# Will this change to a Trainium2 kernel pass its check?

The kernel runs 3 model parts in a row (beit, qwen317, starcoder3) on the 8 cores of one Trainium2 chip. It is written with Tile and Bass and kept as a source tree under src/, which a build step joins into one file. The check builds it, runs it in the instruction-level simulator with the race detector on, and compares the outputs with a reference. The source before the change passes.

## The change

~~~diff
--- a/src/beit/attn.py
+++ b/src/beit/attn.py
@@ -9,7 +9,7 @@
     return (s["a_pa"], (u + 1) // 4) if u % 4 == 3 else (s["a_pd"], u + 1 - (u + 1) // 4)
 def pe(k):
     nc, s, p, pT, v = k.nc.tensor, k.sem, k.sb("b_p"), k.sb("b_pT"), k.sb("b_v")
-    clock.spin(k, 3, 6)
+    clock.spin(k, 3, 3)
     nc.wait_ge(s["l_z"], 2)
     nc.wait_ge(s["l_qe"], 3 * TILES)
     nc.wait_ge(s["l_ve"], TILES)
--- a/src/beit/ln1.py
+++ b/src/beit/ln1.py
@@ -1,13 +1,13 @@
 from src.beit import fold, load
 from src.beit.config import FT, TILES
-from src.common import clock, consts, stream
+from src.common import clock, stream
 from src.common.counts import ROOT_LN1, STAT_LN1
 from src.common.kit import ACT, ADD, MUL, SUB
 SEMS = ("l_z", "l_st", "l_hn", "l_tr", "l_ev", "l_qk", "l_v", "l_qe", "l_ve")
 def dve(k):
     nc, s = k.nc.vector, k.sem
     x, bn, mv = k.sb("b_x"), k.sb("b_bn"), k.sb("b_mv")
-    for i in range(TILES + 4):
+    for i in range(TILES + 3):
         if i < TILES:
             stream.landed(k, nc, load.X[i])
             for c in range(2):
@@ -19,15 +19,12 @@
             normalize(k, 0)
         if 2 <= i <= TILES:
             normalize(k, i - 1)
+        if i == 2:
+            fold.bias_dve(k)
         if i == 3:
-            fold.bias_dve(k)
-        if i == 4:
             fold.value_dve(k)
-        if i == TILES + 3:
-            consts.vecs_dve(k, 1)
-            consts.vecs_dve(k, 2)
-        if i >= 4:
-            n = i - 4
+        if i >= 3:
+            n = i - 3
             nc.wait_ge(s["l_v"], n + 1)
             if n == 0:
                 nc.wait_ge(s["w_d"], 5)
@@ -48,12 +45,12 @@
         if i < TILES:
             nc.wait_ge(s["stat"], STAT_LN1 + i + 1)
             nc.activation(k.sb("b_rs")[:, i : i + 1], k.sb("b_mv")[:, i, 1:2], ACT.Sqrt, bias=k.sb("eps6")[:]).then_inc(s["root"], 1)
+        if i != 1 and i <= TILES:
+            n = max(i - 1, 0)
+            nc.wait_ge(s["l_tr"], n + 1)
+            nc.activation(hT[:, :, n * 128 : (n + 1) * 128], k.bank_bf(n % 2).rearrange("p (j t) -> p j t", j=FT), ACT.Copy).then_inc(s["l_ev"], 1)
         if i == 0:
             fold.scale_act(k)
-        if 2 <= i <= TILES + 1:
-            n = i - 2
-            nc.wait_ge(s["l_tr"], n + 1)
-            nc.activation(hT[:, :, n * 128 : (n + 1) * 128], k.bank_bf(n % 2).rearrange("p (j t) -> p j t", j=FT), ACT.Copy).then_inc(s["l_ev"], 1)
         if i >= 3:
             n = i - 3
             ps, at = k.bank(4 + n % 2), slice(n * 128, (n + 1) * 128)
@@ -77,13 +74,8 @@
         if i == 0:
             fold.bias_pe(k)
             clock.spin(k, 2, 4)
-        if i == 3:
+        if i == 2:
             fold.value_pe(k)
-        if i == TILES:
-            nc.wait_ge(s["w_d"], 5)
-            consts.pe(k, 1)
-            consts.pe(k, 2)
-            clock.spin(k, 3, 4)
         if i >= 1:
             n = i - 1
             if n == 0:
--- a/src/beit/load.py
+++ b/src/beit/load.py
@@ -2,15 +2,20 @@
 from src.beit.config import ORDER, SLOT, TILES
 from src.common.consts import VECS, column
 from src.common.kit import ADD, MUL
-WQKV, BV, SMALL, TOEP, WO, WUP, WDOWN, END = 1, 8, 9, 16, 17, 19, 20, 21
-X = (0, 4, 5, 6, 7)
+WQKV, BV, TOEP, WO, WUP, SMALL, WDOWN, END = 2, 8, 9, 10, 12, 13, 20, 21
+X = (0, 1, 5, 6, 7)
 SEMS = ("b_pre", "b_ga")
 def first_loads(k):
     x, wq = k.ins["beit_x"], k.sb("b_wqkv")
     tiles = [(k.sb("b_x")[:, i, :], x[i * 128 : (i + 1) * 128, :], None) for i in range(TILES)]
     weights = [(wq[:, n, :, :], by_eight(k.ins[f"beit_w_{name}"][:, :]), None) for n, name in enumerate(("q", "k", "v"))]
-    out = tiles[:1] + weights + tiles[1:]
+    out = tiles[:2] + weights + tiles[2:]
     out.append((k.sb("b_bv")[:], k.ins["beit_b_v"][:].partition_broadcast(128), None))
+    bias = k.ins["beit_pos_bias"]
+    out.append((k.sb("b_toep")[:], bass.AP(bias[:, :].tensor, 0, [[1, 128], [1279, 2], [1, 1152]]), None))
+    wo = rows(k, "beit_w_o")
+    out += [(k.sb("b_wo")[:, j : j + 4, :], wo[:, j : j + 4, :], None) for j in (0, 4)]
+    out.append((k.sb("b_wup")[:], rows(k, "beit_w_up"), None))
     assert len(out) == SMALL
     return out
 def loads(k, pid):
@@ -19,11 +24,6 @@
     for i in ORDER:
         a = SLOT[i]
         out.append((k.sb("b_xown")[a * 16 : (a + 1) * 16, :], x[bass.ds(pid * 16 + i * 128, 16), :], None))
-    bias = k.ins["beit_pos_bias"]
-    out.append((k.sb("b_toep")[:], bass.AP(bias[:, :].tensor, 0, [[1, 128], [1279, 2], [1, 1152]]), None))
-    wo = rows(k, "beit_w_o")
-    out += [(k.sb("b_wo")[:, j : j + 4, :], wo[:, j : j + 4, :], None) for j in (0, 4)]
-    out.append((k.sb("b_wup")[:], rows(k, "beit_w_up"), None))
     out.append((k.sb("b_wdown")[:], rows(k, "beit_w_down"), (("l_qe", 3 * TILES), ("l_ve", TILES))))
     assert len(out) == END - SMALL
     return out
--- a/src/common/counts.py
+++ b/src/common/counts.py
@@ -1,4 +1,4 @@
-SEMS = ("root", "flip", "stat", "sent", "first_sent", "end1", "end2", "end3", "end4", "end5")
+SEMS = ("root", "flip", "stat", "sent", "first_sent", "end2", "end3", "end4", "end5")
 ROOT_LN1, ROOT_LN2, ROOT_QIN, ROOT_QK, ROOT_QMLP, ROOT_STAR = 0, 5, 6, 8, 10, 12
 STAT_LN1, STAT_LN2, STAT_QMLP, STAT_STAR = 0, 5, 6, 8
 
--- a/src/main.py
+++ b/src/main.py
@@ -48,21 +48,20 @@
         k.y0_all = nc.dram_tensor("y0_all", [640, 1024], BF)
         k.y1_all = nc.dram_tensor("y1_all", [256, 2048], BF)
         k.sem = sems.take(tc, LOCAL, REMOTE)
-        used = [n for n in plan.tensors if n not in (*second.FIRST_USED, *third.FIRST_USED, *fourth.FIRST_USED)]
-        end1, end2, end3, end4, end5 = (k.sem[f"end{n}"] for n in (1, 2, 3, 4, 5))
-        with tc.tile_critical(name="attention", done={(end1, 1): k.memory(used)}):
+        used = [n for n in plan.tensors if n not in (*third.FIRST_USED, *fourth.FIRST_USED)]
+        end2, end3, end4, end5 = (k.sem[f"end{n}"] for n in (2, 3, 4, 5))
+        with tc.tile_critical(name="layers", done={(end2, 1): k.memory(used), (end2, 2): [k.y0_all[:, :], k.y1_all[:, :]]}):
             first.sp(k)
+            second.sp(k)
             first.pe(k)
+            second.pe(k)
             first.act(k)
+            second.act(k)
             first.dve(k)
+            second.dve(k)
             first.pool(k)
+            second.pool(k)
         rank = nc.partition_id([mybir.EngineType.SP, mybir.EngineType.Activation])
-        with tc.tile_critical(name="hidden", done={(end2, 1): k.memory(second.USED), (end2, 2): [k.y0_all[:, :], k.y1_all[:, :]]}):
-            second.sp(k)
-            second.pe(k)
-            second.act(k)
-            second.dve(k)
-            second.pool(k)
         with tc.If(rank == 0):
             nc.sync.dma_start(out=outs[0][:, :], in_=k.y0_all[:, :], max_dma_last_dim=1024)
             nc.sync.dma_start(out=outs[1][:, :], in_=k.y1_all[:, :], max_dma_last_dim=1024)
--- a/src/qwen/load.py
+++ b/src/qwen/load.py
@@ -1,23 +1,23 @@
 from src.beit.load import END as BEIT_END, rows
 from src.common.kit import MUL
 WQ = BEIT_END
-WGU = WQ + 1
+WKV = WQ + 1
+WGU = WKV + 2
 WO = WGU + 4
-WKV = WO + 1
-WGU2 = WKV + 2
+WGU2 = WO + 1
 WDOWN = WGU2 + 2
 END = WDOWN + 6
 GATE_UP = (WGU, WGU + 1, WGU + 2, WGU + 3, WGU2, WGU2 + 1)
-SEMS = ("q_small_in",)
+SEMS = ("q_small_in", "q_gain")
 def loads(k):
     mixed, normed, handed, joined = (("a_in", 80),), (("h_in1", 16),), (("y_in1", 16), ("ss_in1", 16)), (("h2_in0", 16),)
     def projection(name, lo, n, credits):
         return k.sb("q_wqkv")[:, :, lo : lo + n], rows(k, f"qwen317_w_{name}"), credits
     def gate_up(c, n, credits):
         return k.sb("q_wgu")[:, c, :, n * 256 : (n + 1) * 256], rows(k, f"qwen317_w_{('gate', 'up')[n]}")[:, :, c * 256 : (c + 1) * 256], credits
-    out = [projection("q", 0, 256, None), gate_up(0, 0, None), gate_up(0, 1, None), gate_up(1, 0, mixed), gate_up(1, 1, mixed),
-           (k.sb("q_wo")[:], rows(k, "qwen317_w_o"), normed), projection("k", 256, 128, normed), projection("v", 384, 128, normed),
-           gate_up(2, 0, handed), gate_up(2, 1, handed)]
+    out = [projection("q", 0, 256, None), projection("k", 256, 128, None), projection("v", 384, 128, None), gate_up(0, 0, None),
+           gate_up(0, 1, mixed), gate_up(1, 0, mixed), gate_up(1, 1, mixed), (k.sb("q_wo")[:], rows(k, "qwen317_w_o"), mixed),
+           gate_up(2, 0, normed), gate_up(2, 1, normed)]
     down = rows(k, "qwen317_w_down")
     out += [(k.sb("q_wdown")[:, m, :], down[:, m, :], handed if m < 3 else joined) for m in range(6)]
     assert len(out) == END - WQ
@@ -27,11 +27,17 @@
     for n, name in enumerate(("cos", "sin")):
         k.nc.sync.dma_start(out=k.sb("q_cs")[:, :, n, :], in_=k.ins[f"qwen317_{name}"][:, :].rearrange("(a p) c -> p a c", p=128)).then_inc(s, 16)
     for n, name in enumerate(("qn", "kn")):
-        k.nc.sync.dma_start(out=k.sb("q_gn")[:, n, :], in_=k.ins[f"qwen317_g_{name}"][:].partition_broadcast(128)).then_inc(s, 16)
+        k.nc.sync.dma_start(out=k.sb("q_gnrow")[0:1, n * 128 : (n + 1) * 128], in_=k.ins[f"qwen317_g_{name}"][:].unsqueeze(0)).then_inc(s, 16)
+def gains_pe(k):
+    k.nc.tensor.wait_ge(k.sem["q_small_in"], 64)
+    k.nc.tensor.matmul(k.bank(1)[:, 0:256], k.sb("ones")[0:1, :], k.sb("q_gnrow")[0:1, :], start=True, stop=True).then_inc(k.sem["q_gain"], 1)
+def gains_dve(k):
+    k.nc.vector.wait_ge(k.sem["q_gain"], 1)
+    k.nc.vector.tensor_copy(k.sb("q_gn")[:].rearrange("p n c -> p (n c)"), k.bank(1)[:, 0:256]).then_inc(k.sem["q_gain"], 1)
 def tables_pool(k):
     nc, cs, gn, tab = k.nc.gpsimd, k.sb("q_cs"), k.sb("q_gn"), k.sb("q_tab")
     nc.wait_ge(k.sem["o_d"], 13)
-    nc.wait_ge(k.sem["q_small_in"], 64)
+    nc.wait_ge(k.sem["q_gain"], 2)
     for t in range(4):
         half = slice(0, 64) if t in (0, 3) else slice(64, 128)
         for n, heads in enumerate((slice(0, 2), slice(2, 3))):
--- a/src/qwen/plan.py
+++ b/src/qwen/plan.py
@@ -13,6 +13,7 @@
     assert end <= ACTS + 40_960
     attn3, end = stack(ACTS + 45_568, ("b_hg", (128, 2, 256), BF), ("q_mixT", (128, 2, 2, 128), BF))
     attn4, end = stack(ACTS + 49_152, ("q_tab", (128, 2, 4, 3, 64), F32))
+    gains, _ = stack(ACTS + 56_064, ("q_gnrow", (1, 256), BF))
     recv, end = stack(W1 + 35_328, ("q_recv_o", (128, 2, 2048), BF))
     assert end == W2
     recv2, _ = stack(W2, ("q_recv", (128, 2, 2048), BF))
@@ -25,5 +26,5 @@
                       *mlp.ROWS, ("r_sq", (128, 2, 256), F32), ("r_g", (128, 2, 384), F32), ("r_tok", (128, 2, 64), F32), ("r_rs", (128, 2, 16), F32),
                       ("s_mom", (128, 2, 48), F32), ("s_h", (128, 2, 384), BF))
     assert end <= ACTS + 58_880, end - ACTS
-    return weights + early + attn + attn2 + attn3 + attn4 + recv + recv2 + wide + turned + inputs + tok + part + acts
+    return weights + early + attn + attn2 + attn3 + attn4 + gains + recv + recv2 + wide + turned + inputs + tok + part + acts
 
--- a/src/sections/first.py
+++ b/src/sections/first.py
@@ -17,6 +17,9 @@
     clock.spin(k, 2, 3)
     b_ln1.pe(k)
     b_attn.pe(k)
+    consts.pe(k, 1)
+    consts.pe(k, 2)
+    q_load.gains_pe(k)
     b_oproj.pe(k)
     b_mlp.up_pe(k)
     for a in range(5):
@@ -77,9 +80,12 @@
     consts.dve(k)
     b_ln1.zeros_dve(k)
     b_ln1.dve(k)
+    b_attn.dve(k)
+    consts.vecs_dve(k, 1)
+    consts.vecs_dve(k, 2)
     consts.dve_late(k)
     b_load.small_dve(k)
-    b_attn.dve(k)
+    q_load.gains_dve(k)
     b_oproj.dve(k)
     for a in range(5):
         b_mlp.down_dve(k, a)
@@ -111,8 +117,8 @@
 def pool(k):
     consts.pool(k)
     b_fold.scale_pool(k)
+    b_attn.pool(k)
     b_oproj.residual_pool(k)
-    b_attn.pool(k)
     b_oproj.pool(k)
     q_load.tables_pool(k)
     for a in range(5):
@@ -130,10 +136,7 @@
     stream.issue(k, b_load.first_loads(k), 0)
     consts.loads(k, k.nc.sync, 1)
     consts.loads(k, k.nc.sync, 2)
+    q_load.small_sp(k)
     stream.issue(k, b_load.loads(k, k.nc.sync.partition_id()), b_load.SMALL)
-    q_load.small_sp(k)
     stream.issue(k, q_load.loads(k), b_load.END, b_load.END)
-    for name, count in (("x_o", 8), ("t_a", 9), ("x_d", 3), ("x_ed", 4), ("x_ea", 4), ("h2_in0", 16)):
-        k.nc.sync.wait_ge(k.sem[name], count)
-    k.nc.sync.nop().then_inc(k.sem["end1"], 1)
 
--- a/src/sections/second.py
+++ b/src/sections/second.py
@@ -6,9 +6,6 @@
 from src.star import mlp as s_mlp
 from src.star import norm as s_norm
 Q, S = q_mlp.M, s_mlp.M
-FIRST_USED = ("q_hx0", "q_hx1", "m_tok", "s_hx0", "s_hx1", "s_bup", "q_recv", "q_y1T", "q_y1", "m_hid", "m_silu", "s_mom", "s_t", "s_h", "s_h_all", "s_wup", "s_wdown", "s_bd", "s_res", "s_part", "s_recv", "s_xa", "s_xb", "s_xr")
-USED = (*FIRST_USED, "b_y0", "ident", "pick", "ones", "ones32", "twos32", "eps5", "eps6", "warm", "vecs2", "b_y0T", "q_recv_o", "q_h2T", "q_h2_all", "q_wgu", "q_wdown", "q_part", "q_x1T",
-        "r_sq", "r_g", "r_tok", "r_rs")
 def pe(k):
     q_mlp.up_pe(k, 0, lambda: q_oproj.sum_pe(k, 1))
     q_oproj.square_pe(k, 1)
~~~

## Review

The change moves loads, constants, bank use and section borders. Which files does src/ hold?

~~~text
$ wc -l src/*
    1 src/NAME
   82 src/beit/attn.py
    6 src/beit/config.py
   56 src/beit/fold.py
  102 src/beit/ln1.py
   41 src/beit/load.py
   62 src/beit/mlp.py
   97 src/beit/oproj.py
   25 src/beit/plan.py
   75 src/beit/tail.py
  206 src/build.py
   24 src/common/arena.py
    4 src/common/clock.py
   61 src/common/consts.py
    3 src/common/counts.py
   27 src/common/exchange.py
   22 src/common/kit.py
    5 src/common/layout.py
   81 src/common/mlp.py
   12 src/common/rows.py
    5 src/common/sems.py
   15 src/common/stream.py
   81 src/main.py
   83 src/qwen/attn.py
    3 src/qwen/config.py
   41 src/qwen/load.py
   34 src/qwen/mlp.py
   72 src/qwen/oproj.py
   28 src/qwen/plan.py
   70 src/qwen/qkv.py
  138 src/sections/first.py
   14 src/sections/fourth.py
  111 src/sections/second.py
   30 src/sections/third.py
    3 src/star/config.py
   25 src/star/load.py
   57 src/star/mlp.py
   91 src/star/norm.py
   16 src/star/plan.py
 1909 total
~~~

The change shifts the turns of ln1. What do the loops of src/beit/ln1.py wait on?

~~~text
$ cat -n src/beit/ln1.py | sed -n '1,80p'
1	from src.beit import fold, load
2	from src.beit.config import FT, TILES
3	from src.common import clock, consts, stream
4	from src.common.counts import ROOT_LN1, STAT_LN1
5	from src.common.kit import ACT, ADD, MUL, SUB
6	SEMS = ("l_z", "l_st", "l_hn", "l_tr", "l_ev", "l_qk", "l_v", "l_qe", "l_ve")
7	def dve(k):
8	    nc, s = k.nc.vector, k.sem
9	    x, bn, mv = k.sb("b_x"), k.sb("b_bn"), k.sb("b_mv")
10	    for i in range(TILES + 4):
11	        if i < TILES:
12	            stream.landed(k, nc, load.X[i])
13	            for c in range(2):
14	                nc.bn_stats(out=bn[:, i, c, :], in_=x[:, i, c * 512 : (c + 1) * 512]).then_inc(s["l_st"], 1)
15	            nc.wait_ge(s["l_st"], 2 * i + 2)
16	            nc.bn_aggr(out=mv[:, i, :], in_=bn[:, i, :, :]).then_inc(s["stat"], 1)
17	        if i == 0:
18	            fold.first_dve(k)
19	            normalize(k, 0)
20	        if 2 <= i <= TILES:
21	            normalize(k, i - 1)
22	        if i == 3:
23	            fold.bias_dve(k)
24	        if i == 4:
25	            fold.value_dve(k)
26	        if i == TILES + 3:
27	            consts.vecs_dve(k, 1)
28	            consts.vecs_dve(k, 2)
29	        if i >= 4:
30	            n = i - 4
31	            nc.wait_ge(s["l_v"], n + 1)
32	            if n == 0:
33	                nc.wait_ge(s["w_d"], 5)
34	            nc.tensor_tensor(k.sb("b_v")[:, n, :], k.bank(6 + n % 2)[:, 0:128], k.sb("b_bvb")[:], ADD).then_inc(s["l_ve"], 1)
35	def normalize(k, n):
36	    nc, s, rs = k.nc.vector, k.sem, k.sb("b_rs")[:, n : n + 1]
37	    nc.wait_ge(s["root"], ROOT_LN1 + n + 1)
38	    nc.reciprocal(rs, rs).then_inc(s["flip"], 1)
39	    nc.wait_ge(s["flip"], ROOT_LN1 + n + 1)
40	    nc.tensor_scalar(k.sb("b_h")[:, n, :], k.sb("b_x")[:, n, :], k.sb("b_mv")[:, n, 0:1], rs, SUB, MUL).then_inc(s["l_hn"], 1)
41	def zeros_dve(k):
42	    for head in range(2):
43	        other = slice(64 - head * 64, 128 - head * 64)
44	        k.nc.vector.memset(k.sb("b_qT")[other, head, :], 0.0).then_inc(k.sem["l_z"], 1)
45	def act(k):
46	    nc, s, hT = k.nc.scalar, k.sem, k.sb("b_hT")
47	    for i in range(TILES + 3):
48	        if i < TILES:
49	            nc.wait_ge(s["stat"], STAT_LN1 + i + 1)
50	            nc.activation(k.sb("b_rs")[:, i : i + 1], k.sb("b_mv")[:, i, 1:2], ACT.Sqrt, bias=k.sb("eps6")[:]).then_inc(s["root"], 1)
51	        if i == 0:
52	            fold.scale_act(k)
53	        if 2 <= i <= TILES + 1:
54	            n = i - 2
55	            nc.wait_ge(s["l_tr"], n + 1)
56	            nc.activation(hT[:, :, n * 128 : (n + 1) * 128], k.bank_bf(n % 2).rearrange("p (j t) -> p j t", j=FT), ACT.Copy).then_inc(s["l_ev"], 1)
57	        if i >= 3:
58	            n = i - 3
59	            ps, at = k.bank(4 + n % 2), slice(n * 128, (n + 1) * 128)
60	            nc.wait_ge(s["l_qk"], 2 * n + 2)
61	            if n == 0:
62	                nc.wait_ge(s["w_d"], 3)
63	            for head in range(2):
64	                own = slice(head * 64, head * 64 + 64)
65	                nc.activation(k.sb("b_qT")[own, head, at], ps[own, 0:128], ACT.Identity, bias=k.sb("b_q8")[own], scale=0.125).then_inc(s["l_qe"], 1)
66	            nc.activation(k.sb("b_kT")[:, at], ps[:, 128:256], ACT.Identity, bias=k.sb("b_kb")[:]).then_inc(s["l_qe"], 1)
67	def pe(k):
68	    nc, s, h, hT, w = k.nc.tensor, k.sem, k.sb("b_h"), k.sb("b_hT"), k.sb("b_wf")
69	    for i in range(TILES + 1):
70	        if i < TILES:
71	            nc.wait_ge(s["l_hn"], i + 1)
72	            if i >= 2:
73	                nc.wait_ge(s["l_ev"], i - 1)
74	            for j in range(FT):
75	                t = nc.transpose(k.bank_bf(i % 2)[:, j * 128 : (j + 1) * 128], h[:, i, j::FT], k.sb("ident")[:])
76	            t.then_inc(s["l_tr"], 1)
77	        if i == 0:
78	            fold.bias_pe(k)
79	            clock.spin(k, 2, 4)
80	        if i == 3:
~~~

What do the last lines of src/beit/ln1.py, the projections on pe, wait on and write?

~~~text
$ cat -n src/beit/ln1.py | sed -n '64,102p'
64	                own = slice(head * 64, head * 64 + 64)
65	                nc.activation(k.sb("b_qT")[own, head, at], ps[own, 0:128], ACT.Identity, bias=k.sb("b_q8")[own], scale=0.125).then_inc(s["l_qe"], 1)
66	            nc.activation(k.sb("b_kT")[:, at], ps[:, 128:256], ACT.Identity, bias=k.sb("b_kb")[:]).then_inc(s["l_qe"], 1)
67	def pe(k):
68	    nc, s, h, hT, w = k.nc.tensor, k.sem, k.sb("b_h"), k.sb("b_hT"), k.sb("b_wf")
69	    for i in range(TILES + 1):
70	        if i < TILES:
71	            nc.wait_ge(s["l_hn"], i + 1)
72	            if i >= 2:
73	                nc.wait_ge(s["l_ev"], i - 1)
74	            for j in range(FT):
75	                t = nc.transpose(k.bank_bf(i % 2)[:, j * 128 : (j + 1) * 128], h[:, i, j::FT], k.sb("ident")[:])
76	            t.then_inc(s["l_tr"], 1)
77	        if i == 0:
78	            fold.bias_pe(k)
79	            clock.spin(k, 2, 4)
80	        if i == 3:
81	            fold.value_pe(k)
82	        if i == TILES:
83	            nc.wait_ge(s["w_d"], 5)
84	            consts.pe(k, 1)
85	            consts.pe(k, 2)
86	            clock.spin(k, 3, 4)
87	        if i >= 1:
88	            n = i - 1
89	            if n == 0:
90	                nc.wait_ge(s["w_pool"], FT - len(fold.ON_ACT))
91	                nc.wait_ge(s["w_act"], len(fold.ON_ACT))
92	            nc.wait_ge(s["l_ev"], n + 1)
93	            if n >= 2:
94	                nc.wait_ge(s["l_qe"], 3 * (n - 1))
95	                nc.wait_ge(s["l_ve"], n - 1)
96	            at = slice(n * 128, (n + 1) * 128)
97	            for m in range(3):
98	                for j in range(FT):
99	                    wj, hj = w[:, m, j, :], hT[:, j, at]
100	                    out = k.bank(6 + n % 2)[:, 0:128] if m == 2 else k.bank(4 + n % 2)[:, m * 128 : (m + 1) * 128]
101	                    mm = nc.matmul(out, hj if m == 2 else wj, wj if m == 2 else hj, start=j == 0, stop=j == FT - 1)
102	                mm.then_inc(s["l_v" if m == 2 else "l_qk"], 1)
~~~

The constants of groups 1 and 2 move on pe and dve. Which bank and which semaphores does src/common/consts.py use for them?

~~~text
$ cat -n src/common/consts.py | sed -n '1,61p'
1	from concourse import mybir
2	from src.common.kit import ADD, BF, F32, FREE
3	PACKS = (
4	    (("beit_b_q", 1), ("beit_b_k", 1)),
5	    (("beit_g_m", 8), ("beit_b_m", 8), ("beit_b_up", 4), ("beit_b_down", 8), ("beit_ls_m", 8)),
6	    (("qwen317_g_a", 16), ("qwen317_g_m", 16), ("starcoder3_g_m", 24), ("starcoder3_b_m", 24), ("starcoder3_b_up", 6)),
7	)
8	WIDTH = tuple(sum(n for _, n in pack) for pack in PACKS)
9	SEMS = ("c_pool", "c_d", "c_v0", "c_v1", "c_v2", "c_p")
10	VECS = (7, 8, 9)
11	PLACE = ((3, 600), (2, 0), (2, 64))
12	MASKED = -1e30
13	def rows():
14	    return [("ident", (128, 128), BF), ("flip", (128, 128), BF), ("pick", (128, 16), BF), ("spread", (128, 240), BF), ("ident32", (128, 128), F32), ("ones", (128, 128), BF),
15	            *((f"vecs{p}", (128, w), F32) for p, w in enumerate(WIDTH)),
16	            ("mask", (128, 128), BF), ("warm", (128, 8), F32), ("ones32", (128, 1), F32), ("twos32", (128, 1), F32), ("eps6", (128, 1), F32), ("eps5", (128, 1), F32)]
17	def column(k, name, j, n=1):
18	    for p, pack in enumerate(PACKS):
19	        at = 0
20	        for other, count in pack:
21	            if other == name:
22	                return k.sb(f"vecs{p}")[:, at + j : at + j + n]
23	            at += count
24	    raise KeyError(name)
25	def loads(k, engine, p):
26	    at = 0
27	    for name, n in PACKS[p]:
28	        src = k.ins[name][:].rearrange("(j f) -> j f", f=128)
29	        engine.dma_start(out=k.sb(f"vec_rows{p}")[at : at + n, :], in_=src).then_inc(k.sem[f"c_v{p}"], 16)
30	        at += n
31	def pool(k):
32	    nc, s = k.nc.gpsimd, k.sem["c_pool"]
33	    for name in ("ident", "flip", "mask"):
34	        nc.memset(k.sb(name)[:], 0.0).then_inc(s, 1)
35	    differ, least = mybir.AluOpType.not_equal, mybir.AluOpType.is_ge
36	    for n, (name, step, base, op, fill) in enumerate((("ident", -1, 0, differ, 1.0), ("flip", 1, -127, differ, 1.0), ("mask", -1, 0, least, MASKED))):
37	        t = k.sb(name)[:]
38	        nc.wait_ge(s, n + 1)
39	        nc.affine_select(out=t, in_=t, pattern=[[step, 128]], compare_op=op, fill=fill, base=base, channel_multiplier=1).then_inc(s, 1)
40	def dve(k):
41	    nc, s = k.nc.vector, k.sem
42	    for name, value in (("eps6", 1e-6), ("eps5", 1e-5), ("ones", 1.0), ("ones32", 1.0), ("twos32", 2.0), ("spread", 0.0)):
43	        nc.memset(k.sb(name)[:], value).then_inc(s["c_d"], 1)
44	def turned(k, p):
45	    return k.bank_bf(PLACE[p][0])[:, PLACE[p][1] : PLACE[p][1] + WIDTH[p]]
46	def vecs_dve(k, p):
47	    k.nc.vector.wait_ge(k.sem["c_p"], 3 if p else 1)
48	    k.nc.vector.tensor_copy(k.sb(f"vecs{p}")[:], turned(k, p)).then_inc(k.sem["c_d"], 1)
49	def dve_late(k):
50	    nc, s, ident = k.nc.vector, k.sem, k.sb("ident")
51	    nc.wait_ge(s["c_pool"], 4)
52	    nc.tensor_copy(k.sb("ident32")[:], ident[:]).then_inc(s["c_d"], 1)
53	    with k.nc.allow_low_precision("sums of zeros and one 1 are exact"):
54	        nc.tensor_reduce(k.sb("pick")[:], ident[:].rearrange("p (r q) -> p q r", q=16), axis=FREE, op=ADD).then_inc(s["c_d"], 1)
55	    nc.wait_ge(s["c_d"], 11)
56	    nc.tensor_copy(k.sb("spread")[:, 112:128], k.sb("pick")[:]).then_inc(s["c_d"], 1)
57	def pe(k, p):
58	    nc, s, n = k.nc.tensor, k.sem, WIDTH[p]
59	    nc.wait_ge(s["c_pool"], 4)
60	    nc.wait_ge(s[f"c_v{p}"], 16 * len(PACKS[p]))
61	    nc.transpose(turned(k, p), k.sb(f"vec_rows{p}")[0:n, :], k.sb("ident")[0:n, 0:n]).then_inc(s["c_p"], 1)
~~~

The change moves fold.bias_dve, fold.value_dve and fold.value_pe one turn earlier. Which banks and counts does src/beit/fold.py use?

~~~text
$ cat -n src/beit/fold.py | sed -n '1,56p'
1	from src.beit import load
2	from src.beit.config import FT
3	from src.common import consts, stream
4	from src.common.consts import VECS, column
5	from src.common.kit import ACT, ADD, F32, MUL
6	SEMS = ("w_pool", "w_act", "w_b", "w_d")
7	ON_ACT = (1, 3, 5, 7)
8	def ready(k, engine, n=3):
9	    for m in range(n):
10	        stream.landed(k, engine, load.WQKV + m)
11	def scale_pool(k):
12	    nc, s = k.nc.gpsimd, k.sem
13	    nc.wait_ge(s["w_d"], 1)
14	    ready(k, nc)
15	    for j in range(FT):
16	        if j not in ON_ACT:
17	            nc.tensor_scalar(k.sb("b_wf")[:, :, j, :], k.sb("b_wqkv")[:, :, j, :], k.sb("b_g32")[:, j : j + 1], 0.0, MUL, ADD).then_inc(s["w_pool"], 1)
18	def scale_act(k):
19	    nc, s = k.nc.scalar, k.sem
20	    nc.wait_ge(s["w_d"], 1)
21	    ready(k, nc)
22	    for j in ON_ACT:
23	        nc.activation(k.sb("b_wf")[:, :, j, :], k.sb("b_wqkv")[:, :, j, :], ACT.Copy, scale=k.sb("b_g32")[:, j : j + 1]).then_inc(s["w_act"], 1)
24	def bias_pe(k):
25	    nc, s, w, b = k.nc.tensor, k.sem, k.sb("b_wqkv"), k.sb("b_gb")[:, 1, :]
26	    nc.wait_ge(s["w_d"], 1)
27	    ready(k, nc)
28	    for n in range(2):
29	        for j in range(FT):
30	            mm = nc.matmul(k.bank(3)[:, n : n + 1], w[:, n, j, :], b[:, j : j + 1], start=j == 0, stop=j == FT - 1)
31	    mm.then_inc(s["w_b"], 1)
32	    for j in range(FT):
33	        mm = nc.matmul(k.bank(3)[0:1, 128:256], b[:, j : j + 1], w[:, 2, j, :], start=j == 0, stop=j == FT - 1)
34	    mm.then_inc(s["w_b"], 1)
35	def value_pe(k):
36	    nc, s = k.nc.tensor, k.sem
37	    nc.wait_ge(s["w_d"], 4)
38	    nc.matmul(k.bank(2)[:, 0:128], k.sb("b_one")[0:1, :], k.sb("b_vrow")[0:1, :], start=True, stop=True).then_inc(s["w_b"], 1)
39	def first_dve(k):
40	    nc, s = k.nc.vector, k.sem
41	    nc.wait_ge(s["b_ga"], 32)
42	    nc.memset(k.sb("b_one")[0:1, :], 1.0)
43	    nc.tensor_copy(k.sb("b_g32")[:], k.sb("b_gb")[:, 0, :]).then_inc(s["w_d"], 1)
44	def bias_dve(k):
45	    nc, s = k.nc.vector, k.sem
46	    nc.wait_ge(s["w_b"], 2)
47	    consts.vecs_dve(k, 0)
48	    nc.wait_ge(s["c_d"], VECS[0])
49	    nc.tensor_scalar(k.sb("b_q8")[:], k.bank(3)[:, 0:1], column(k, "beit_b_q", 0), 0.125, ADD, MUL).then_inc(s["w_d"], 1)
50	    nc.tensor_scalar(k.sb("b_kb")[:], k.bank(3)[:, 1:2], column(k, "beit_b_k", 0), 0.0, ADD, ADD).then_inc(s["w_d"], 1)
51	    nc.tensor_copy(k.sb("b_vrow")[0:1, :], k.bank(3)[0:1, 128:256]).then_inc(s["w_d"], 1)
52	def value_dve(k):
53	    nc, s = k.nc.vector, k.sem
54	    nc.wait_ge(s["w_b"], 3)
55	    stream.landed(k, nc, load.BV)
56	    nc.tensor_tensor(k.sb("b_bvb")[:], k.bank(2)[:, 0:128], k.sb("b_bv")[:], ADD).then_inc(s["w_d"], 1)
~~~

The attention part gains neighbours on pe, dve and pool. Which banks, tiles and counts does src/beit/attn.py use?

~~~text
$ cat -n src/beit/attn.py | sed -n '1,80p'
1	from src.beit import load
2	from src.beit.config import ORDER, TILES
3	from src.common import clock, exchange, stream
4	from src.common.kit import ACT, FREE, MAX
5	UNITS, DEPTH = 2 * TILES, 3
6	SEMS = ("a_s", "a_max", "a_exp", "a_rec", "a_pt", "a_pd", "a_pa", "a_av", "a_mix", "a_sent")
7	REMOTE = ("a_in",)
8	def emptied(s, u):
9	    return (s["a_pa"], (u + 1) // 4) if u % 4 == 3 else (s["a_pd"], u + 1 - (u + 1) // 4)
10	def pe(k):
11	    nc, s, p, pT, v = k.nc.tensor, k.sem, k.sb("b_p"), k.sb("b_pT"), k.sb("b_v")
12	    clock.spin(k, 3, 6)
13	    nc.wait_ge(s["l_z"], 2)
14	    nc.wait_ge(s["l_qe"], 3 * TILES)
15	    nc.wait_ge(s["l_ve"], TILES)
16	    stream.landed(k, nc, load.TOEP)
17	    for u in range(DEPTH):
18	        scores(k, u)
19	    for u in range(UNITS):
20	        nc.wait_ge(s["a_exp"], u + 1)
21	        if u:
22	            nc.wait_ge(*emptied(s, u - 1))
23	        for c in range(TILES):
24	            tr = nc.transpose(k.bank_bf(6)[:, c * 128 : (c + 1) * 128], p[:, u % DEPTH, c * 128 : (c + 1) * 128], k.sb("ident")[:])
25	        tr.then_inc(s["a_pt"], 1)
26	        if u + DEPTH < UNITS:
27	            scores(k, u + DEPTH)
28	        nc.wait_ge(*emptied(s, u))
29	        if u:
30	            nc.wait_ge(s["a_mix"], u)
31	        head = u % 2 * 64
32	        for c in range(TILES):
33	            mm = nc.matmul(k.bank(7)[:, 0:64], pT[:, u % 2, c * 128 : (c + 1) * 128], v[:, c, head : head + 64], start=c == 0, stop=c == TILES - 1)
34	        mm.then_inc(s["a_av"], 1)
35	def scores(k, u):
36	    nc, i, head = k.nc.tensor, ORDER[u // 2], u % 2
37	    ps, u0 = banks(k, u), 512 - 128 * i
38	    for lo, hi in ((0, 512), (512, 640)):
39	        nc.matmul(ps[:, lo:hi], k.sb("flip")[:], k.sb("b_toep")[:, head, u0 + lo : u0 + hi], start=True, stop=False)
40	        mm = nc.matmul(ps[:, lo:hi], k.sb("b_qT")[:, head, i * 128 : (i + 1) * 128], k.sb("b_kT")[:, lo:hi], start=False, stop=True)
41	    mm.then_inc(k.sem["a_s"], 1)
42	def banks(k, u):
43	    return k.bank(2 * (u % DEPTH), 2)
44	def dve(k):
45	    nc, s = k.nc.vector, k.sem
46	    for u in range(-2, UNITS):
47	        if u + 2 < UNITS:
48	            n = u + 2
49	            nc.wait_ge(s["a_s"], n + 1)
50	            nc.tensor_reduce(k.sb("b_nmax")[:, n : n + 1], banks(k, n)[:, 0:640], axis=FREE, op=MAX, negate=True).then_inc(s["a_max"], 1)
51	        if u >= 0:
52	            nc.wait_ge(s["a_exp"], u + 1)
53	            nc.reciprocal(k.sb("b_rec")[:, u : u + 1], k.sb("b_sum")[:, u : u + 1]).then_inc(s["a_rec"], 1)
54	            if u % 4 != 3:
55	                nc.wait_ge(s["a_pt"], u + 1)
56	                if u >= 2:
57	                    nc.wait_ge(s["a_av"], u - 1)
58	                nc.tensor_copy(k.sb("b_pT")[:, u % 2, :], k.bank_bf(6)[:, 0:640]).then_inc(s["a_pd"], 1)
59	def act(k):
60	    nc, s = k.nc.scalar, k.sem
61	    for u in range(UNITS + 2):
62	        if u < UNITS:
63	            nc.wait_ge(s["a_max"], u + 1)
64	            if u >= DEPTH:
65	                nc.wait_ge(s["a_pt"], u - DEPTH + 1)
66	            nc.activation(k.sb("b_p")[:, u % DEPTH, :], banks(k, u)[:, 0:640], ACT.Exp, bias=k.sb("b_nmax")[:, u : u + 1],
67	                          accum_out=k.sb("b_sum")[:, u : u + 1]).then_inc(s["a_exp"], 1)
68	        if 1 <= u <= UNITS and u % 4 == 0:
69	            n = u - 1
70	            nc.wait_ge(s["a_pt"], n + 1)
71	            nc.wait_ge(s["a_av"], n - 1)
72	            nc.activation(k.sb("b_pT")[:, 1, :], k.bank_bf(6)[:, 0:640], ACT.Copy).then_inc(s["a_pa"], 1)
73	        if u >= 2:
74	            n = u - 2
75	            nc.wait_ge(s["a_av"], n + 1)
76	            nc.wait_ge(s["a_rec"], n + 1)
77	            nc.activation(k.sb("b_mix")[:, n // 2, n % 2 * 64 : n % 2 * 64 + 64], k.bank(7)[:, 0:64], ACT.Copy,
78	                          scale=k.sb("b_rec")[:, n : n + 1]).then_inc(s["a_mix"], 1)
79	def pool(k):
80	    for a in range(TILES):
~~~

Working ln1 through with TILES turns shows no cycle: PE turn 2 needs l_hn 3, set by normalize(2) ahead of value_dve. The attention loop awaits every a_exp, so banks 1 and 2 are free then. Open: who overwrites banks 1 and 2 before dve copies them; vec_rows overlap; q_gnrow overlap. Which banks does src/beit/oproj.py use?

~~~text
$ cat -n src/beit/oproj.py | sed -n '1,80p'
1	from src.beit import load
2	from src.beit.config import FT, OWN, TILES
3	from src.common import clock, exchange, stream
4	from src.common.consts import column
5	from src.common.counts import ROOT_LN2, STAT_LN2
6	from src.common.kit import ACT, ADD, MUL, SUB
7	SEMS = ("o_p", "o_d", "o_a", "o_xb", "h_sent")
8	RESIDUAL = 19
9	QUARTERS, QUARTER = 4, 256
10	REMOTE = ("h_in0", "h_in1")
11	HALF = FT // 2
12	PIECE = 4
13	def pe(k):
14	    nc, s, ident, mixo, h2 = k.nc.tensor, k.sem, k.sb("ident"), k.sb("b_mixo"), k.sb("b_h2")
15	    clock.spin(k, 5, 10)
16	    nc.wait_ge(s["a_in"], exchange.LANDED * TILES)
17	    turn(nc, (k.bank_bf(0), k.bank_bf(1)), mixo, ident, s["o_p"])
18	    nc.wait_ge(s["o_d"], 1)
19	    nc.wait_ge(s["o_a"], 1)
20	    for n in range(QUARTERS):
21	        for j in range(FT):
22	            if n == 0 and j % HALF == 0:
23	                stream.landed(k, nc, load.WO + j // HALF)
24	            mm = nc.matmul(quarter(k, n), k.sb("b_mixT")[:, j, :], k.sb("b_wo")[:, j, n * QUARTER : (n + 1) * QUARTER], start=j == 0, stop=j == FT - 1)
25	        mm.then_inc(s["o_p"], 1)
26	    turn(nc, (k.bank_bf(4), k.bank_bf(5)), h2, ident, s["o_p"], ((s["o_d"], 15), (s["o_a"], 2)))
27	    nc.wait_ge(s["o_d"], 12)
28	    for j in range(FT):
29	        t = nc.transpose(k.bank(6 + j // HALF)[:, j % HALF * OWN : (j % HALF + 1) * OWN], k.sb("b_x1")[:, j * 128 : (j + 1) * 128], k.sb("ident32")[0:OWN, 0:OWN])
30	        if j % HALF == HALF - 1:
31	            t.then_inc(s["o_p"], 1)
32	def quarter(k, n):
33	    return k.bank(n)[0:OWN, 0:QUARTER]
34	def residual_pool(k):
35	    nc, s, xb = k.nc.gpsimd, k.sem["o_xb"], k.sb("b_xb")
36	    nc.wait_ge(k.sem["l_ve"], TILES)
37	    for n in range(7):
38	        stream.landed(k, nc, load.SMALL + n)
39	    nc.tensor_tensor(xb[:], k.sb("b_bo")[:], k.sb("b_lsa")[:], MUL).then_inc(s, 1)
40	    nc.wait_ge(s, 1)
41	    nc.tensor_tensor(xb[:], xb[:], k.sb("b_xown")[:], ADD).then_inc(s, 1)
42	def turn(nc, banks, src, ident, done, ready=None):
43	    for j in range(FT):
44	        if ready and j % HALF == 0:
45	            nc.wait_ge(*ready[j // HALF])
46	        t = nc.transpose(banks[j // HALF][:, j % HALF * OWN : (j % HALF + 1) * OWN], src[:, j * 128 : (j + 1) * 128], ident[0:OWN, 0:OWN])
47	        if j % HALF == HALF - 1:
48	            t.then_inc(done, 1)
49	def dve(k):
50	    nc, s, x1, xb = k.nc.vector, k.sem, k.sb("b_x1"), k.sb("b_xb")
51	    bn, mv, rs = k.sb("b_bn")[0:OWN], k.sb("b_mv")[0:OWN], k.sb("b_rs")[0:OWN]
52	    nc.wait_ge(s["o_p"], 1)
53	    nc.tensor_copy(k.sb("b_mixT")[:, 0:HALF, :], k.bank_bf(0)[:, 0 : HALF * OWN].rearrange("p (j t) -> p j t", t=OWN)).then_inc(s["o_d"], 1)
54	    nc.wait_ge(s["o_xb"], 2)
55	    for n in range(QUARTERS):
56	        at = slice(n * QUARTER, (n + 1) * QUARTER)
57	        nc.wait_ge(s["o_p"], 3 + n)
58	        nc.tensor_tensor(x1[:, at], quarter(k, n), k.sb("b_lsa")[:, at], MUL).then_inc(s["o_d"], 1)
59	        nc.wait_ge(s["o_d"], 3 * n + 2)
60	        nc.tensor_tensor(x1[:, at], x1[:, at], xb[:, at], ADD).then_inc(s["o_d"], 1)
61	        nc.wait_ge(s["o_d"], 3 * n + 3)
62	        nc.bn_stats(out=bn[:, n // 2, n % 2, :], in_=x1[:, at]).then_inc(s["o_d"], 1)
63	    nc.wait_ge(s["o_d"], 13)
64	    nc.bn_aggr(out=mv[:, 0, :], in_=bn[:, 0:2, :, :].rearrange("p a b c -> p (a b) c")).then_inc(s["stat"], 1)
65	    nc.wait_ge(s["root"], ROOT_LN2 + 1)
66	    nc.reciprocal(rs[:, 0:1], rs[:, 0:1]).then_inc(s["flip"], 1)
67	    nc.wait_ge(s["flip"], ROOT_LN2 + 1)
68	    nc.scalar_tensor_tensor(rs[:, 1:2], mv[:, 0, 0:1], -1.0, rs[:, 0:1], MUL, MUL).then_inc(s["o_d"], 1)
69	    nc.tensor_scalar(k.sb("b_h2")[:, 0:512], x1[:, 0:512], mv[:, 0, 0:1], rs[:, 0:1], SUB, MUL).then_inc(s["o_d"], 1)
70	    nc.wait_ge(s["o_p"], 7)
71	    for j in range(HALF):
72	        nc.tensor_scalar(k.sb("b_h2T")[:, j, :], k.bank_bf(4)[:, j * OWN : (j + 1) * OWN], column(k, "beit_g_m", j), column(k, "beit_b_m", j), MUL, ADD).then_inc(s["o_d"], 1)
73	    for h in range(2):
74	        nc.wait_ge(s["o_p"], 9 + h)
75	        src = k.bank(6 + h)[:, 0 : HALF * OWN].rearrange("p (j a q) -> p a j q", j=HALF, q=16)
76	        out = k.sb("b_xbT")[:, :, h * HALF : (h + 1) * HALF, :]
77	        for a in range(TILES):
78	            bias = k.sb("b_bdl")[:, h * HALF : (h + 1) * HALF].unsqueeze(2).to_broadcast([128, HALF, 16])
79	            nc.tensor_tensor(out[:, a, :, :], src[:, a, :, :], bias, ADD).then_inc(s["o_d"], 1)
80	def act(k):
~~~

Memory placement decides whether vec_rows1, vec_rows2 and q_gnrow are shared with live tiles. Where does src/beit/plan.py put the BEiT tiles and the constant rows?

~~~text
$ cat -n src/beit/plan.py | sed -n '1,25p'
1	from src.common.arena import stack
2	from src.common.kit import BF, F32
3	from src.common.layout import ACTS, TAIL, W1
4	def plan():
5	    weights, _ = stack(W1, ("b_toep", (128, 2, 1152), BF), ("b_wqkv", (128, 3, 8, 128), BF), ("b_wo", (128, 8, 1024), BF),
6	                       ("b_wup", (128, 8, 512), BF), ("b_wdown", (128, 4, 1024), BF))
7	    folded, _ = stack(W1 + 35_328, ("b_wf", (128, 3, 8, 128), BF), ("b_bvb", (128, 128), F32), ("b_vrow", (1, 128), F32), ("b_one", (1, 128), F32),
8	                      ("b_kb", (128, 1), F32))
9	    weights2, _ = stack(ACTS + 40_960, ("b_p", (128, 3, 640), BF))
10	    packs, _ = stack(ACTS + 55_296, ("vec_rows0", (128, 128), BF), ("vec_rows1", (128, 128), BF), ("vec_rows2", (128, 128), BF))
11	    first, _ = stack(ACTS, ("b_x", (128, 5, 1024), BF), ("b_hT", (128, 8, 640), BF))
12	    attn, end = stack(ACTS + 20_480, ("b_qT", (128, 2, 640), BF), ("b_kT", (128, 640), BF), ("b_v", (128, 5, 128), BF),
13	                      ("b_pT", (128, 2, 640), BF), ("b_mix", (128, 5, 128), BF), ("b_gb", (128, 2, 8), BF), ("b_g32", (128, 8), F32))
14	    assert end <= ACTS + 30_720
15	    ring, _ = stack(ACTS + 30_720, ("b_h", (128, 5, 1024), BF))
16	    mlp, _ = stack(ACTS, ("b_h2T_all", (128, 8, 8, 80), BF), ("b_recv", (128, 5, 1024), BF), ("b_part", (128, 5, 1024), BF),
17	                   ("b_hidT", (128, 4, 640), BF), ("b_h2", (80, 1024), BF), ("b_h2T", (128, 8, 80), BF))
18	    keep, end = stack(ACTS + 40_960, ("b_x1", (80, 1024), F32), ("b_xb", (80, 1024), F32), ("b_bo", (80, 1024), BF),
19	                      ("b_lsa", (80, 1024), BF), ("b_mixo", (80, 1024), BF), ("b_mixT", (128, 8, 80), BF), ("b_bv", (128, 128), BF),
20	                      ("b_xown", (80, 1024), BF), ("b_bn", (128, 5, 2, 6), F32), ("b_mv", (128, 5, 2), F32), ("b_rs", (128, 5), F32),
21	                      ("b_nmax", (128, 10), F32), ("b_sum", (128, 10), F32), ("b_rec", (128, 10), F32), ("b_q8", (128, 1), F32),
22	                      ("b_bdl", (128, 8), F32), ("b_lsmT", (128, 8), F32), ("b_xbT", (128, 5, 8, 16), F32), ("b_y0T", (128, 5, 128), BF),
23	                      ("b_ytmp", (128, 2, 8, 16), F32), ("b_ysq", (128, 2, 128), BF), ("b_y0", (128, 5, 128), BF))
24	    assert end <= TAIL, end - ACTS
25	    return weights + weights2 + packs + folded + first + attn + ring + mlp + keep
~~~

PE oproj turns write bank 1 bytes 0 to 639 after waiting only for a_in; gains_dve reads bank 1 bytes 0 to 1023. Vectors 1 and 2 in bank 2 are covered by o_d 1. q_gnrow at 56064 to 56576 lies in b_mixT, written after o_p. What does attn pool wait on?

~~~text
$ cat -n src/beit/attn.py | sed -n '76,82p'
76	            nc.wait_ge(s["a_rec"], n + 1)
77	            nc.activation(k.sb("b_mix")[:, n // 2, n % 2 * 64 : n % 2 * 64 + 64], k.bank(7)[:, 0:64], ACT.Copy,
78	                          scale=k.sb("b_rec")[:, n : n + 1]).then_inc(s["a_mix"], 1)
79	def pool(k):
80	    for a in range(TILES):
81	        k.nc.gpsimd.wait_ge(k.sem["a_mix"], 2 * a + 2)
82	        exchange.scatter(k, k.sb("b_mixo")[a * 16 : (a + 1) * 16, :], k.sb("b_mix")[:, a, :], "R (S q) f -> S q (R f)", "a_in", "a_sent")
~~~

The act side of the output projection may copy bank 1. What does it wait on and write?

~~~text
$ cat -n src/beit/oproj.py | sed -n '80,97p'
80	def act(k):
81	    nc, s = k.nc.scalar, k.sem
82	    nc.wait_ge(s["o_p"], 2)
83	    nc.activation(k.sb("b_mixT")[:, HALF:FT, :], k.bank_bf(1)[:, 0 : HALF * OWN].rearrange("p (j t) -> p j t", t=OWN), ACT.Copy).then_inc(s["o_a"], 1)
84	    nc.wait_ge(s["stat"], STAT_LN2 + 1)
85	    nc.activation(k.sb("b_rs")[0:OWN, 0:1], k.sb("b_mv")[0:OWN, 0, 1:2], ACT.Sqrt, bias=k.sb("eps6")[0:OWN]).then_inc(s["root"], 1)
86	    nc.wait_ge(s["o_d"], 14)
87	    nc.activation(k.sb("b_h2")[:, 512:1024], k.sb("b_x1")[:, 512:1024], ACT.Identity, bias=k.sb("b_rs")[0:OWN, 1:2], scale=k.sb("b_rs")[0:OWN, 0:1]).then_inc(s["o_a"], 1)
88	    nc.wait_ge(s["o_p"], 8)
89	    for j in range(HALF):
90	        nc.activation(k.sb("b_h2T")[:, HALF + j, :], k.bank_bf(5)[:, j * OWN : (j + 1) * OWN], ACT.Identity,
91	                      bias=column(k, "beit_b_m", HALF + j), scale=column(k, "beit_g_m", HALF + j)).then_inc(s["o_a"], 1)
92	def pool(k):
93	    for p in range(FT // PIECE):
94	        on_act = p * PIECE // HALF
95	        k.nc.gpsimd.wait_ge(k.sem["o_a" if on_act else "o_d"], (p + 1) * PIECE - HALF + 2 if on_act else 15 + (p + 1) * PIECE)
96	        at = slice(p * PIECE, (p + 1) * PIECE)
97	        exchange.spread(k, k.sb("b_h2T_all")[:, :, at, :], k.sb("b_h2T")[:, at, :], "R p j t -> S p R j t", f"h_in{p}", "h_sent")
~~~

attn pool waits for a_mix only before its scatters, and no q_gain wait stands before the turn on PE, so bank 1 stays open as a likely race. The bank size decides whether bank 1 of gains_pe and bank_bf(1) of the turn are the same bytes. The kit defines bank, memory and sb. How do they resolve a bank number?

~~~text
$ cat -n src/common/kit.py | sed -n '1,22p'
1	from concourse import mybir
2	BF = mybir.dt.bfloat16
3	F32 = mybir.dt.float32
4	ADD, SUB, MUL = mybir.AluOpType.add, mybir.AluOpType.subtract, mybir.AluOpType.mult
5	MAX = mybir.AluOpType.max
6	FREE = mybir.AxisListType.X
7	ACT = mybir.ActivationFunctionType
8	CORES = 8
9	class Kit:
10	    def __init__(self, tc, ins, outs, arena):
11	        self.tc, self.nc, self.ins, self.outs, self.arena = tc, tc.nc, ins, outs, arena
12	        self.sem = {}
13	    def sb(self, name):
14	        return self.arena.tensors[name]
15	    def memory(self, names):
16	        return [*(self.sb(name)[:] for name in names), self.arena.psum[:]]
17	    def bank(self, b, n=1):
18	        return self.arena.psum[:, b * 512 : (b + n) * 512]
19	    def bank_bf(self, b, n=1):
20	        return self.bank(b, n).bitcast(BF)
21	    def warm(self, name, n):
22	        self.nc.scalar.activation(self.sb("warm")[:, n : n + 1], self.sb("eps6")[:], getattr(ACT, name))
~~~

The spin on PE stands between gains_pe and the turn. Which bank does src/common/clock.py write, and does it wait on anything?

~~~text
$ cat -n src/common/clock.py | sed -n '1,4p'
1	def spin(k, bank, count):
2	    ident = k.sb("ident")[:]
3	    for _ in range(count):
4	        k.nc.tensor.matmul(k.bank(bank), ident, ident.unsqueeze(1).to_broadcast([128, 4, 128]), start=True, stop=True)
~~~

src/common/clock.py lines 1 to 4 hold no wait, and the oproj spin names bank 5. So nothing read between gains_pe and the bank 1 transposes waits for the dve copy.

## Verdict

1. The change shifts ln1, constants and loads, merges two sections, and adds gains_pe (matmul into bank 1, columns 0:256) with gains_dve, which copies bank 1 after q_gain 1.
2. ln1 worked through: PE turn 2 needs l_hn 3, set by normalize(2) before value_dve waits for w_b 3; l_tr, l_ev, l_qe and l_ve find their increments. No cycle found.
3. attn.py line 20 waits for every a_exp before constants and gains on PE, so the score banks are free then. Bank 2 is protected afterwards: oproj.py line 18 waits for o_d 1, which dve issues after both vecs copies.
4. vec_rows1, vec_rows2 and q_gnrow (ACTS+56064, 512 bytes) lie inside b_mixT (ACTS+55296 to 56576). It is written after o_p 1 and o_p 2, which follow the PE reads.
5. Before, the gains came by DMA and used no bank. Now oproj.pe spins in bank 5, waits only for a_in, and transposes into bank_bf(1) at oproj.py line 17, before its o_d wait. a_in follows a_mix (attn.py line 81), which ends with a_rec, ahead of gains_dve on dve. No wait orders the copy before the transposes: 1024 bytes read, 640 overwritten, same bank. This likely fires.
6. Open: the removed end1 waits, the earlier q_wo and gate/up credits, and later bank users of the merged section. These weigh less.

Forecast: data race.

## The check

~~~text
tile_stack_beit_qwen317_starcoder3.py: 37 modules, 1739 lines
E   concourse.bass_interp.WorkerRaceCondition: Worker process crashed during simulation: 1 (exit code 1), 3 (exit code 1), 5 (exit code 1), 6 (exit code 1), 7 (exit code 1)
E   Worker 1 raised bass_rust.PsumBankConflict: PSUM bank conflict (core 0): PE WRITE(psum_all) and the earlier DVE READ(psum_all) both use PSUM bank 1, partitions 0-31, and nothing orders them: the earlier instruction is DVE instruction #81 and engine PE is only synchronized with DVE instructions through #73. Two engines may not access one 2048-byte PSUM bank within the same 32-partition quadrant at the same time, reads included and whether or not their bytes overlap (here partitions 0-127 on DVE and 0-127 on PE): the bank is one single-ported RAM per partition and the hardware does not arbitrate. On trn2 the NEFF runs to completion and NRT reports TRAINIUM_NC_ERROR_TYPE_PSUM_COLLISION (NRT_EXEC_COMPLETED_WITH_ERR, code 1004), a colliding read can return corrupted data and a colliding Activation or DVE write is mostly dropped; measured for every pairing of a PE write, an Activation read or write and a DVE read or write in one block, clean across quadrants and across banks. Order the two with a semaphore wait, or put them on different banks. (neuron-cc's scheduler fences such pairs, 
E   Prior Instruction I-2370 : DVE TensorCopy wait:S[q_gain]>=1 out=[dt.bfloat16@timed_kernel/q_gn_169_set:[[256, 128], [1, 256]]] in=[dt.float32@psum_all_set+512:[[4096, 128], [1, 256]]]  update:S[q_gain]++1 layer=timed_kernel
E   Current Instruction I-1080 :  PE Matmult out=[dt.bfloat16@psum_all_set+1024:[[8192, 128], [1, 80]]] in=[dt.bfloat16@timed_kernel/ident_95_set:[[128, 80], [1, 80]], dt.bfloat16@timed_kernel/b_mixo_144_set+512:[[1024, 80], [1, 128]]] start_tensor_calc=True stop_tensor_calc=True is_transpose=True tile_size=(128, 128) tile_position=(0, 0)  layer=timed_kernel
E   Prior READ AP: PhysicalAccessPattern(ap=[[4096, 128], [1, 256]], offset=512, dtype=dt.float32, dynamic_ap_info=None, memref='psum_all', memsetref='psum_all_set', shape_register=None, bass_ap=None)
E   Current WRITE AP: PhysicalAccessPattern(ap=[[8192, 128], [1, 80]], offset=1024, dtype=dt.bfloat16, dynamic_ap_info=None, memref='psum_all', memsetref='psum_all_set', shape_register=None, bass_ap=None)
E   Prior Instruction Traceback:
E     File "test_sim_stack_beit_qwen317_starcoder3.py", line 1161, in test_tile_stack_beit_qwen317_starcoder3
E       _rtest()
E     File "test_sim_stack_beit_qwen317_starcoder3.py", line 867, in test_tile_stack_beit_qwen317_starcoder3
E       _ret = tile_stack_beit_qwen317_starcoder3_kernel(tc, ins, outs)
E     File "src/main.py:60, in tile_stack_beit_qwen317_starcoder3_kernel
E       sections_first__dve(k)
E     File "src/sections/first.py:88, in sections_first__dve
E       qwen_load__gains_dve(k)
E     File "src/qwen/load.py:36, in qwen_load__gains_dve
E       k.nc.vector.tensor_copy(k.sb("q_gn")[:].rearrange("p n c -> p (n c)"), k.bank(1)[:, 0:256]).then_inc(k.sem["q_gain"], 1)
E   Current Instruction Traceback:
E     File "test_sim_stack_beit_qwen317_starcoder3.py", line 1161, in test_tile_stack_beit_qwen317_starcoder3
E       _rtest()
E     File "test_sim_stack_beit_qwen317_starcoder3.py", line 867, in test_tile_stack_beit_qwen317_starcoder3
E       _ret = tile_stack_beit_qwen317_starcoder3_kernel(tc, ins, outs)
E     File "src/main.py:56, in tile_stack_beit_qwen317_starcoder3_kernel
E       sections_first__pe(k)
E     File "src/sections/first.py:23, in sections_first__pe
E       beit_oproj__pe(k)
E     File "src/beit/oproj.py:17, in beit_oproj__pe
E       beit_oproj__turn(nc, (k.bank_bf(0), k.bank_bf(1)), mixo, ident, s["o_p"])
E     File "src/beit/oproj.py:46, in beit_oproj__turn
E       t = nc.transpose(banks[j // beit_oproj__HALF][:, j % beit_oproj__HALF * beit_config__OWN : (j % beit_oproj__HALF + 1) * beit_config__OWN], src[:, j * 128 : (j + 1) * 128], ident[0:beit_config__OWN, 0:beit_config__OWN])
E   (The other workers' errors are in this exception's `raised`, and on stderr.)
1 failed
~~~

## Finding the cause

The check confirmed the bank 1 hazard between gains_dve and the oproj transposes. The gain row can move to bank 3: the quarter that writes it comes after the o_d 1 wait at oproj.py line 18. Is the kernel free of the conflict with that bank, and does anything else appear?

PsumBankConflict on PSUM bank 1: the copy in gains_dve (src/qwen/load.py line 36) reads it, and the PE transpose of turn (src/beit/oproj.py line 46, called at line 17) writes it with nothing in between that orders them. On PE, gains_pe is followed by a spin in bank 5 and the a_in wait; a_in follows a_mix and a_rec, and dve finishes a_rec in b_attn.dve before it reaches gains_dve. The wait for o_d 1 comes only after both halves of the turn. The added gains_pe and gains_dve with bank(1) set this off. In bank 3 the next PE write is the fourth quarter of oproj.pe, behind o_d 1, which dve increments after gains_dve. The last attention scores there, unit 7, are awaited through a_exp.

~~~diff
--- a/src/qwen/load.py
+++ b/src/qwen/load.py
@@ -30,10 +30,10 @@
         k.nc.sync.dma_start(out=k.sb("q_gnrow")[0:1, n * 128 : (n + 1) * 128], in_=k.ins[f"qwen317_g_{name}"][:].unsqueeze(0)).then_inc(s, 16)
 def gains_pe(k):
     k.nc.tensor.wait_ge(k.sem["q_small_in"], 64)
-    k.nc.tensor.matmul(k.bank(1)[:, 0:256], k.sb("ones")[0:1, :], k.sb("q_gnrow")[0:1, :], start=True, stop=True).then_inc(k.sem["q_gain"], 1)
+    k.nc.tensor.matmul(k.bank(3)[:, 0:256], k.sb("ones")[0:1, :], k.sb("q_gnrow")[0:1, :], start=True, stop=True).then_inc(k.sem["q_gain"], 1)
 def gains_dve(k):
     k.nc.vector.wait_ge(k.sem["q_gain"], 1)
-    k.nc.vector.tensor_copy(k.sb("q_gn")[:].rearrange("p n c -> p (n c)"), k.bank(1)[:, 0:256]).then_inc(k.sem["q_gain"], 1)
+    k.nc.vector.tensor_copy(k.sb("q_gn")[:].rearrange("p n c -> p (n c)"), k.bank(3)[:, 0:256]).then_inc(k.sem["q_gain"], 1)
 def tables_pool(k):
     nc, cs, gn, tab = k.nc.gpsimd, k.sb("q_cs"), k.sb("q_gn"), k.sb("q_tab")
     nc.wait_ge(k.sem["o_d"], 13)
~~~

The bank conflict between gains_dve and the oproj turn should go away, since o_d 1 orders the copy before the next PE write of bank 3. The kernel likely passes; the open part of this expectation is the merged second section without the end1 waits.

~~~text
tile_stack_beit_qwen317_starcoder3.py: 37 modules, 1739 lines
E   concourse.bass_interp.WorkerRaceCondition: Worker process crashed during simulation: 1 (exit code 1), 2 (exit code 1), 3 (exit code 1), 4 (exit code 1), 5 (exit code 1), 7 (exit code 1), 8 (exit code 1)
E   Worker 1 raised bass_rust.PsumBankConflict: PSUM bank conflict (core 0): PE WRITE(psum_all) and the earlier Activation READ(psum_all) both use PSUM bank 0, partitions 0-31, and nothing orders them: the earlier instruction is Activation instruction #110 and engine PE is only synchronized with Activation instructions through #108. Two engines may not access one 2048-byte PSUM bank within the same 32-partition quadrant at the same time, reads included and whether or not their bytes overlap (here partitions 0-127 on Activation and 0-127 on PE): the bank is one single-ported RAM per partition and the hardware does not arbitrate. On trn2 the NEFF runs to completion and NRT reports TRAINIUM_NC_ERROR_TYPE_PSUM_COLLISION (NRT_EXEC_COMPLETED_WITH_ERR, code 1004), a colliding read can return corrupted data and a colliding Activation or DVE write is mostly dropped; measured for every pairing of a PE write, an Activation read or write and a DVE read or write in one block, clean across quadrants and across banks. Order the two with a semaphore wait, or put them on different banks. (neuron-cc's
E   Prior Instruction I-2153 : ACT Activation wait:S[t_p]>=12 out=[dt.bfloat16@timed_kernel/b_y0_161_set+512:[[640, 128], [1, 128]]] in=[dt.bfloat16@psum_all_set:[[8192, 128], [1, 128]], 0, 1, 0] func=ActivationFunctionType.Copy  update:S[t_a]++1 layer=timed_kernel
E   Current Instruction I-1487 :  PE Matmult wait:S[m_o]>=1 out=[dt.float32@psum_all_set:[[4096, 128], [1, 512]]] in=[dt.bfloat16@timed_kernel/q_wgu_164_set:[[24576, 128], [1, 512]], dt.bfloat16@timed_kernel/q_hx0_189_set:[[2048, 128], [1, 128]]] start_tensor_calc=True stop_tensor_calc=False tile_size=(128, 128) tile_position=(0, 0)  layer=timed_kernel
E   Prior READ AP: PhysicalAccessPattern(ap=[[8192, 128], [1, 128]], offset=0, dtype=dt.bfloat16, dynamic_ap_info=None, memref='psum_all', memsetref='psum_all_set', shape_register=None, bass_ap=None)
E   Current WRITE AP: PhysicalAccessPattern(ap=[[4096, 128], [1, 512]], offset=0, dtype=dt.float32, dynamic_ap_info=None, memref='psum_all', memsetref='psum_all_set', shape_register=None, bass_ap=None)
E   Prior Instruction Traceback:
E     File "test_sim_stack_beit_qwen317_starcoder3.py", line 1161, in test_tile_stack_beit_qwen317_starcoder3
E       _rtest()
E     File "test_sim_stack_beit_qwen317_starcoder3.py", line 867, in test_tile_stack_beit_qwen317_starcoder3
E       _ret = tile_stack_beit_qwen317_starcoder3_kernel(tc, ins, outs)
E     File "src/main.py:58, in tile_stack_beit_qwen317_starcoder3_kernel
E       sections_first__act(k)
E     File "src/sections/first.py:78, in sections_first__act
E       beit_tail__rows_act(k, a)
E     File "src/beit/tail.py:69, in beit_tail__rows_act
E       nc.activation(k.sb("b_y0")[:, a, :], k.bank_bf(a % 2)[:, 0:128], common_kit__ACT.Copy).then_inc(s["t_a"], 1)
E   Current Instruction Traceback:
E     File "test_sim_stack_beit_qwen317_starcoder3.py", line 1161, in test_tile_stack_beit_qwen317_starcoder3
E       _rtest()
E     File "test_sim_stack_beit_qwen317_starcoder3.py", line 867, in test_tile_stack_beit_qwen317_starcoder3
E       _ret = tile_stack_beit_qwen317_starcoder3_kernel(tc, ins, outs)
E     File "src/main.py:57, in tile_stack_beit_qwen317_starcoder3_kernel
E       sections_second__pe(k)
E     File "src/sections/second.py:10, in sections_second__pe
E       qwen_mlp__up_pe(k, 0, lambda: qwen_oproj__sum_pe(k, 1))
E     File "src/qwen/mlp.py:21, in qwen_mlp__up_pe
E       mm = nc.matmul(k.bank(u % 2), k.sb(f"q_hx{a}")[:, j, :], k.sb("q_wgu")[:, c, j, :], start=j == 0, stop=j == qwen_config__FT - 1)
E   (The other workers' errors are in this exception's `raised`, and on stderr.)
1 failed
~~~

The bank 1 conflict is gone; a new one names bank 0, read by rows_act in tail.py line 69 and written by up_pe of the second section. How many t_a increments are there, and which banks do the tail rows use?

~~~text
$ cat -n src/beit/tail.py | sed -n '1,75p'
1	from src.beit.config import EARLY, FT, ORDER, TILES
2	from src.common import exchange, rows
3	from src.common.consts import column
4	from src.common.kit import ACT, ADD, MUL
5	SEMS = ("t_p", "t_d", "t_a", "t_g", "y_sent")
6	SUM = (1, 2, 5, 6, 7)
7	REMOTE = ("y_in0", "y_in1", "ss_in0", "ss_in1", "y0_in")
8	LAND = (16, 16, 16, 32, 48)
9	def reduce_pe(k, a):
10	    nc, s = k.nc.tensor, k.sem
11	    nc.wait_ge(s[f"d_in{min(a, EARLY)}"], LAND[a] if a < EARLY else LAND[TILES - 1])
12	    if a == 2:
13	        nc.wait_ge(s["d_ed"], 4)
14	        nc.wait_ge(s["d_ea"], 4)
15	    if a == 4:
16	        nc.wait_ge(s["t_a"], 4)
17	    for j in range(FT):
18	        mm = nc.matmul(bank(k, a)[:, j * 16 : (j + 1) * 16], k.sb("b_recv")[:, a, j * 128 : (j + 1) * 128], k.sb("pick")[:, 0:16], start=True, stop=True)
19	    mm.then_inc(s["t_p"], 1)
20	def bank(k, a):
21	    return k.bank((0, 1, 6, 7, 5)[a])
22	def reduce_dve(k, a):
23	    nc, s, tmp = k.nc.vector, k.sem, k.sb("b_ytmp")[:, a % 2, :, :]
24	    nc.wait_ge(s["t_p"], SUM[a])
25	    if a >= 2:
26	        nc.wait_ge(s["t_d"], 2 * a - 2)
27	    scale = k.sb("b_lsmT")[:].unsqueeze(2).to_broadcast([128, FT, 16])
28	    nc.tensor_tensor(tmp, bank(k, a)[:, 0:128].rearrange("p (j q) -> p j q", q=16), scale, MUL).then_inc(s["t_d"], 1)
29	    nc.wait_ge(s["t_d"], 2 * a + 1)
30	    nc.tensor_tensor(k.sb("b_y0T")[:, a, :], tmp.rearrange("p j q -> p (j q)"), k.sb("b_xbT")[:, a, :, :].rearrange("p j q -> p (j q)"), ADD).then_inc(s["t_d"], 1)
31	def square_act(k, a):
32	    nc, s = k.nc.scalar, k.sem
33	    nc.wait_ge(s["t_d"], 2 * a + 2)
34	    nc.activation(k.sb("b_ysq")[:, a, :], k.sb("b_y0T")[:, a, :], ACT.Square).then_inc(s["t_a"], 1)
35	def square_pe(k, a):
36	    nc, s = k.nc.tensor, k.sem
37	    nc.wait_ge(s["t_a"], a + 1)
38	    nc.wait_ge(s["d_ea" if a else "d_ed"], 3)
39	    for j in range(FT):
40	        mm = nc.matmul(k.bank(4 + a)[0:16, 0:1], k.sb("b_ysq")[:, a, j * 16 : (j + 1) * 16], k.sb("ones")[:, 0:1], start=j == 0, stop=j == FT - 1)
41	    mm.then_inc(s["t_p"], 1)
42	def square_out(k, a):
43	    nc, s = k.nc.scalar, k.sem
44	    nc.wait_ge(s["t_p"], a + 3)
45	    nc.activation(k.sb("q_ss")[:, a : a + 1], k.bank(4 + a)[0:16, 0:1], ACT.Copy).then_inc(s["t_a"], 1)
46	def gain_dve(k, a):
47	    nc, s = k.nc.vector, k.sem
48	    nc.wait_ge(s["t_d"], 2 * a + 2)
49	    out = k.sb("b_hg")[:, a, :].rearrange("p (n c) -> p n c", n=2)
50	    for n in range(2):
51	        op = nc.tensor_tensor(rows.tiles(out[:, n, :]), rows.tiles(k.sb("b_y0T")[:, a, :]), rows.each_token(column(k, "qwen317_g_a", 8 * n, 8), 8), MUL)
52	    op.then_inc(s["t_g"], 1)
53	def early_pool(k, a):
54	    k.nc.gpsimd.wait_ge(k.sem["t_g"], a + 1)
55	    exchange.spread(k, k.sb("q_h_all")[:, a, :, :], k.sb("b_hg")[:, a, :], "R p t -> S p R t", f"y_in{a}", "y_sent")
56	def square_pool(k, a):
57	    k.nc.gpsimd.wait_ge(k.sem["t_a"], a + 3)
58	    exchange.spread(k, k.sb("q_ss_all")[:, a : a + 1], k.sb("q_ss")[:, a : a + 1], "R q c -> S (R q) c", f"ss_in{a}", "y_sent")
59	def rows_pe(k, a):
60	    nc, s = k.nc.tensor, k.sem
61	    nc.wait_ge(s["t_d"], 2 * a + 2)
62	    nc.wait_ge(s["q_un"], 2)
63	    if a >= 2:
64	        nc.wait_ge(s["t_a"], a + 3)
65	    nc.transpose(k.bank_bf(a % 2)[:, 0:128], k.sb("b_y0T")[:, a, :], k.sb("ident")[:]).then_inc(s["t_p"], 1)
66	def rows_act(k, a):
67	    nc, s = k.nc.scalar, k.sem
68	    nc.wait_ge(s["t_p"], a + 8)
69	    nc.activation(k.sb("b_y0")[:, a, :], k.bank_bf(a % 2)[:, 0:128], ACT.Copy).then_inc(s["t_a"], 1)
70	def rows_pool(k):
71	    def place(a):
72	        tile = k.y0_all[ORDER[a] * 128 : ORDER[a] * 128 + 128, :]
73	        return lambda rank: tile[16 * rank : 16 * rank + 16, :].rearrange("q (j f) -> j q f", j=FT)
74	    k.nc.gpsimd.wait_ge(k.sem["t_a"], 9)
75	    exchange.to_first(k, [(place(a), k.sb("b_y0")[:, a, :]) for a in range(TILES)], "y0_in")
~~~

The writer is q_mlp.up_pe. Which waits stand before its first matmuls?

~~~text
$ cat -n src/qwen/mlp.py | sed -n '1,34p'
1	from src.common import stream
2	from src.common.kit import ACT, MUL
3	from src.common.mlp import CHUNK, CHUNKS, ordered
4	from src.qwen import load
5	from src.qwen.config import FT
6	class M:
7	    arrived, gathered, input, tiles, order = "h2_in", "q_h2_all", "q_hx", FT, 0
8	    down, down_load, part, recv = "q_wdown", load.WDOWN, "q_part", "q_recv"
9	    unit, half, first, chunks, sent = 0, 0, 0, 4, 32
10	def up_pe(k, u, halfway=None):
11	    nc, s, a, c = k.nc.tensor, k.sem, u // CHUNKS, u % CHUNKS
12	    if a == 0:
13	        stream.landed(k, nc, load.GATE_UP[2 * c])
14	        stream.landed(k, nc, load.GATE_UP[2 * c + 1])
15	    if u >= 2:
16	        nc.wait_ge(s["m_h"], u - 1)
17	    for j in range(FT):
18	        ordered(k, M, a, j)
19	        if halfway and j == FT // 2:
20	            halfway()
21	        mm = nc.matmul(k.bank(u % 2), k.sb(f"q_hx{a}")[:, j, :], k.sb("q_wgu")[:, c, j, :], start=j == 0, stop=j == FT - 1)
22	    mm.then_inc(s["m_u"], 1)
23	def up_act(k, u):
24	    nc, s = k.nc.scalar, k.sem
25	    nc.wait_ge(s["m_u"], u + 1)
26	    if u >= 2:
27	        nc.wait_ge(s["m_h"], u - 1)
28	    nc.activation(k.sb("m_silu")[:, u % 2, :], k.bank(u % 2)[:, 0:CHUNK], ACT.Silu).then_inc(s["m_s"], 1)
29	def up_dve(k, u):
30	    nc, s = k.nc.vector, k.sem
31	    nc.wait_ge(s["m_s"], u + 1)
32	    if u >= 2:
33	        nc.wait_ge(s["m_t"], u - 1)
34	    nc.tensor_tensor(k.sb("m_tok")[:, u % 2, :], k.bank(u % 2)[:, CHUNK : 2 * CHUNK], k.sb("m_silu")[:, u % 2, :], MUL).then_inc(s["m_h"], 1)
~~~

Among the removed waits were x_o, x_d, x_ed and x_ea. Which accesses in src/qwen/oproj.py do those semaphores guard?

~~~text
$ cat -n src/qwen/oproj.py | sed -n '1,72p'
1	from src.common import exchange, rows, stream
2	from src.common.consts import column
3	from src.common.counts import ROOT_QMLP, STAT_QMLP
4	from src.common.kit import ACT, ADD, FREE, MUL
5	from src.qwen import load
6	from src.qwen.config import D, FT
7	SEMS = ("x_o", "x_ed", "x_ea", "x_p", "x_d", "x_sq")
8	REMOTE = ("o_in0", "o_in1", "h2_in0", "h2_in1")
9	def pe(k, a, c0=0, c1=4):
10	    nc, s = k.nc.tensor, k.sem
11	    if a == 0 and c0 == 0:
12	        stream.landed(k, nc, load.WO)
13	    nc.wait_ge(s["q_me"], a + 1)
14	    if a:
15	        nc.wait_ge(s["x_ed"], 2)
16	        nc.wait_ge(s["x_ea"], 2)
17	    for c in range(c0, c1):
18	        if a == 0 and c < 2:
19	            nc.wait_ge(s["q_pe"], 1)
20	        for g in range(2):
21	            mm = nc.matmul(k.bank(4 + c), k.sb("q_mixT")[:, a, g, :], k.sb("q_wo")[:, g, c * 512 : (c + 1) * 512], start=g == 0, stop=g == 1)
22	        mm.then_inc(s["x_o"], 1)
23	def empty_dve(k, a):
24	    for c in (0, 2):
25	        k.nc.vector.wait_ge(k.sem["x_o"], 4 * a + c + 1)
26	        k.nc.vector.tensor_copy(k.sb("q_part")[:, a, c * 512 : (c + 1) * 512], k.bank(4 + c)).then_inc(k.sem["x_ed"], 1)
27	def empty_act(k, a):
28	    for c in (1, 3):
29	        k.nc.scalar.wait_ge(k.sem["x_o"], 4 * a + c + 1)
30	        k.nc.scalar.activation(k.sb("q_part")[:, a, c * 512 : (c + 1) * 512], k.bank(4 + c), ACT.Copy).then_inc(k.sem["x_ea"], 1)
31	def empty_pool(k, a):
32	    nc, s = k.nc.gpsimd, k.sem
33	    nc.wait_ge(s["x_ed"], 2 * a + 2)
34	    nc.wait_ge(s["x_ea"], 2 * a + 2)
35	    exchange.scatter(k, k.sb("q_recv_o")[:, a, :], k.sb("q_part")[:, a, :], "R (S q) c -> S (R q) c", f"o_in{a}", "p_sent")
36	def sum_pe(k, a):
37	    nc, s = k.nc.tensor, k.sem
38	    nc.wait_ge(s[f"o_in{a}"], exchange.LANDED)
39	    if a == 0:
40	        nc.wait_ge(s["q_ex"], 4)
41	    else:
42	        nc.wait_ge(s["root"], ROOT_QMLP + 1)
43	    rows.add_up(k, k.bank(3), k.sb("q_recv_o")[:, a, :], FT).then_inc(s["x_p"], 1)
44	def square_pe(k, a):
45	    nc, s = k.nc.tensor, k.sem
46	    nc.wait_ge(s["stat"], STAT_QMLP + a + 1)
47	    nc.matmul(k.bank(3)[:, 256:272], k.sb("ones32")[:].to_broadcast([128, 128]), k.sb("r_tok")[:, a, 0:16], start=True, stop=True).then_inc(s["x_p"], 1)
48	def rows_dve(k, a):
49	    nc, s, x1 = k.nc.vector, k.sem, k.sb("q_x1T")[:, a, :]
50	    nc.wait_ge(s["x_p"], 2 * a + 1)
51	    y0 = k.sb("b_y0T")[:, a, :].unsqueeze(1).to_broadcast([128, 2, 128])
52	    nc.tensor_tensor(x1.rearrange("p (n c) -> p n c", n=2), k.bank(3)[:, 0:256].rearrange("p (n c) -> p n c", n=2), y0, ADD).then_inc(s["x_d"], 1)
53	    nc.wait_ge(s["x_d"], 3 * a + 1)
54	    gain = rows.each_token(column(k, "qwen317_g_m", 0, FT), FT)
55	    nc.tensor_tensor(rows.tiles(k.sb("r_g")[:, a, 0:256]), rows.tiles(x1), gain, MUL).then_inc(s["x_d"], 1)
56	    nc.wait_ge(s["x_sq"], a + 1)
57	    nc.tensor_reduce(k.sb("r_tok")[:, a, 0:16], rows.by_token(k.sb("r_sq")[:, a, :]), axis=FREE, op=ADD).then_inc(s["stat"], 1)
58	def rows_act(k, a):
59	    nc, s = k.nc.scalar, k.sem
60	    nc.wait_ge(s["x_d"], 3 * a + 1)
61	    nc.activation(k.sb("r_sq")[:, a, :], k.sb("q_x1T")[:, a, :], ACT.Square).then_inc(s["x_sq"], 1)
62	    nc.wait_ge(s["x_p"], 2 * a + 2)
63	    nc.activation(k.sb("r_rs")[:, a, :], k.bank(3)[:, 256:272], ACT.Sqrt, bias=k.sb("eps6")[:], scale=1.0 / D).then_inc(s["root"], 1)
64	def norm_dve(k, a):
65	    nc, s, rs = k.nc.vector, k.sem, k.sb("r_rs")[:, a, :]
66	    nc.wait_ge(s["root"], ROOT_QMLP + a + 1)
67	    nc.reciprocal(rs, rs).then_inc(s["flip"], 1)
68	    nc.wait_ge(s["flip"], ROOT_QMLP + a + 1)
69	    nc.tensor_tensor(rows.tiles(k.sb("q_h2T")[:, a, :]), rows.tiles(k.sb("r_g")[:, a, 0:256]), rows.each_tile(rs, FT), MUL).then_inc(s["x_d"], 1)
70	def norm_pool(k, a):
71	    k.nc.gpsimd.wait_ge(k.sem["x_d"], 3 * a + 3)
72	    exchange.spread(k, k.sb("q_h2_all")[:, a, :, :], k.sb("q_h2T")[:, a, :], "R p c -> S p R c", f"h2_in{a}", "sent")
~~~

The MLP helper shared by both models writes banks and q_part in the second section. Which banks and waits does it use?

~~~text
$ cat -n src/common/mlp.py | sed -n '1,80p'
1	from src.common import exchange, stream
2	from src.common.kit import ACT, BF
3	CHUNKS, CHUNK = 3, 256
4	SEMS = ("m_o", "m_u", "m_s", "m_h", "m_t", "m_e", "m_d", "m_ed", "m_ea", "p_sent")
5	REMOTE = ("p_in0", "p_in1", "p_in2", "p_in3", "p_last")
6	ROWS = [("m_hid", (128, 2, 6, 128), BF), ("m_silu", (128, 2, CHUNK), BF)]
7	FIRST_BANK = 2
8	def order_dve(k, M, a):
9	    nc, s = k.nc.vector, k.sem
10	    nc.wait_ge(s[f"{M.arrived}{a}"], exchange.LANDED)
11	    if M.half and a:
12	        nc.wait_ge(s["p_sent"], M.sent)
13	    for g in range(M.tiles // 4):
14	        out = k.sb(f"{M.input}{a}")[:, 4 * g : 4 * g + 4, :].rearrange("p j (r q) -> p r j q", q=16)
15	        src = k.sb(M.gathered)[:, a, :, 64 * g : 64 * g + 64].rearrange("p r (j q) -> p r j q", q=16)
16	        nc.tensor_copy(out, src).then_inc(s["m_o"], 1)
17	def ordered(k, M, a, j):
18	    if j % 4 == 0:
19	        k.nc.tensor.wait_ge(k.sem["m_o"], M.order + M.tiles // 4 * a + j // 4 + 1)
20	def turn_pe(k, M, u):
21	    nc, s, n, a = k.nc.tensor, k.sem, M.unit + u, u // CHUNKS
22	    nc.wait_ge(s["m_h"], n + 1)
23	    nc.wait_ge(s["m_e"], n)
24	    if u % CHUNKS == 0:
25	        nc.wait_ge(s["m_ed"], (M.first + M.chunks * a) // 2)
26	    for m in range(2):
27	        t = nc.transpose(k.bank_bf(4)[:, m * 128 : (m + 1) * 128], k.sb("m_tok")[:, n % 2, m * 128 : (m + 1) * 128], k.sb("ident")[:])
28	    t.then_inc(s["m_t"], 1)
29	def turn_dve(k, M, u):
30	    nc, s, n, a, c = k.nc.vector, k.sem, M.unit + u, u // CHUNKS, u % CHUNKS
31	    nc.wait_ge(s["m_t"], n + 1)
32	    if c == 0 and M.half:
33	        nc.wait_ge(s["m_d"], M.before * (a + 1))
34	    nc.tensor_copy(k.sb("m_hid")[:, a, 2 * c : 2 * c + 2, :], k.bank_bf(4)[:, 0:CHUNK].rearrange("p (m t) -> p m t", m=2)).then_inc(s["m_e"], 1)
35	def down_pe(k, M, a, last_turn):
36	    nc, s = k.nc.tensor, k.sem
37	    for c in range(M.chunks):
38	        n = M.first + M.chunks * a + c
39	        if c >= 4:
40	            nc.wait_ge(s["m_ea" if c % 2 else "m_ed"], (n - 4) // 2 + 1)
41	        elif c == 0 and n:
42	            nc.wait_ge(s["m_ed"], n // 2)
43	            nc.wait_ge(s["m_ea"], n // 2)
44	        for m in range(6):
45	            if c == 0 and a == 0:
46	                stream.landed(k, nc, M.down_load + m)
47	            if c == 0 and m == 0:
48	                nc.wait_ge(s["m_e"], M.unit + CHUNKS * a + 2)
49	            if c == 0 and m == 4:
50	                last_turn()
51	                nc.wait_ge(s["m_e"], M.unit + CHUNKS * (a + 1))
52	            bank = FIRST_BANK if c == 0 else 4 + c % 4
53	            mm = nc.matmul(k.bank(bank), k.sb("m_hid")[:, a, m, :], k.sb(M.down)[:, m, c * 512 : (c + 1) * 512], start=m == 0, stop=m == 5)
54	        mm.then_inc(s["m_d"], 1)
55	def down_dve(k, M, a):
56	    empty(k, k.nc.vector, M, a, 0)
57	def down_act(k, M, a):
58	    empty(k, k.nc.scalar, M, a, 1)
59	def empty(k, engine, M, a, odd):
60	    s = k.sem
61	    if M.sent:
62	        engine.wait_ge(s["p_sent"], M.sent)
63	    for c in range(odd, M.chunks, 2):
64	        engine.wait_ge(s["m_d"], M.first + M.chunks * a + c + 1)
65	        out, ps = k.sb(M.part)[:, a, c * 512 : (c + 1) * 512], k.bank(4 + c % 4 if c else FIRST_BANK)
66	        if odd:
67	            engine.activation(out, ps, ACT.Copy).then_inc(s["m_ea"], 1)
68	        else:
69	            engine.tensor_copy(out, ps).then_inc(s["m_ed"], 1)
70	def down_pool_in_two(k, M, a):
71	    nc, s, n, half = k.nc.gpsimd, k.sem, M.first + M.chunks * a, M.chunks // 2
72	    for lo, hi, landed in ((0, half, f"p_in{M.half + a}"), (half, M.chunks, "p_last")):
73	        nc.wait_ge(s["m_ed"], n // 2 + (hi + 1) // 2)
74	        nc.wait_ge(s["m_ea"], n // 2 + hi // 2)
75	        at = slice(lo * 512, hi * 512)
76	        exchange.scatter(k, k.sb(M.recv)[:, a, at], k.sb(M.part)[:, a, at], "R (S q) c -> S (R q) c", landed, "p_sent")
77	def down_pool(k, M, a):
78	    nc, s, n = k.nc.gpsimd, k.sem, M.first + M.chunks * (a + 1)
79	    nc.wait_ge(s["m_ed"], n // 2)
80	    nc.wait_ge(s["m_ea"], n // 2)
~~~

The sync queue runs on into the star loads without the end1 waits. Which tiles and credits do these loads carry?

~~~text
$ cat -n src/star/load.py | sed -n '1,25p'
1	from src.beit.load import rows
2	from src.common.mlp import CHUNK, CHUNKS
3	from src.qwen.load import END as QWEN_END
4	WUP = QWEN_END
5	LATE = WUP + CHUNKS
6	BUP = LATE + 1
7	BDOWN = BUP + 1
8	WDOWN = BDOWN + 1
9	END = WDOWN + 2 * CHUNKS
10	LAST = 23
11	def loads(k):
12	    out, up = [], rows(k, "starcoder3_w_up")
13	    for c in range(CHUNKS):
14	        at = slice(c * CHUNK, (c + 1) * CHUNK)
15	        out.append((k.sb("s_wup")[:, 0:LAST, at], up[:, 0:LAST, at], (("u_m", 4), ("h2_in0", 16))))
16	    out.append((k.sb("s_wup")[:, LAST, :], up[:, LAST, :], (("x_p", 3),)))
17	    out.append((k.sb("s_bup")[0:1, :], k.ins["starcoder3_b_up"][:].unsqueeze(0), (("m_o", 8),)))
18	    bias = k.ins["starcoder3_b_down"][:].rearrange("(j c) -> j c", j=8)
19	    out.append((k.sb("s_bd")[:], bias.unsqueeze(1).to_broadcast([8, 16, 384]), None))
20	    down = rows(k, "starcoder3_w_down")
21	    windows = (("m_u", 4), ("p_in0", 16)), (("m_u", 5),), (("m_u", 6),)
22	    for m in range(2 * CHUNKS):
23	        out.append((k.sb("s_wdown")[:, m, :], down[:, m, :], windows[m // 2]))
24	    assert len(out) == END - WUP
25	    return out
~~~

Star tiles are placed over memory of the first section. At which offsets does src/star/plan.py place them?

~~~text
$ cat -n src/star/plan.py | sed -n '1,16p'
1	from src.common.arena import stack
2	from src.common.kit import BF, F32
3	from src.common.layout import ACTS, W1, W2
4	def plan():
5	    up, end = stack(W1, ("s_wup", (128, 24, 768), BF), ("s_bd", (128, 384), BF), ("s_res", (128, 2, 384), F32),
6	                    ("s_xa", (128, 256), BF), ("s_xb", (128, 384), BF), ("s_xr", (128, 2, 384), BF))
7	    assert end <= W2
8	    recv, end = stack(W2 + 8_192, ("s_recv", (128, 2, 3072), BF), ("s_y2", (128, 2, 384), BF), ("s_t", (128, 2, 256), F32))
9	    assert end <= W2 + 24_576
10	    down, _ = stack(W2 + 24_576, ("s_wdown", (128, 6, 3072), BF))
11	    outs, end = stack(W2 + 73_728, ("y2_sb0", (128, 8, 384), BF), ("y2_sb1", (128, 8, 384), BF))
12	    assert end <= ACTS
13	    wide, end = stack(ACTS + 16_384, ("s_h_all", (128, 2, 8, 384), BF), ("s_part", (128, 2, 3072), BF))
14	    assert end == ACTS + 40_960
15	    inputs = stack(ACTS + 8_192, ("s_hx0", (128, 24, 128), BF), ("s_bup", (1, 768), BF))[0] + stack(ACTS, ("s_hx1", (128, 24, 128), BF))[0]
16	    return up + recv + down + outs + wide + inputs
~~~

t_a takes 2 from square_act, 2 from square_out and 5 from rows_act, and rows_act reads banks 0 and 1. Before its first matmul, up_pe for unit 0 waits for loads and m_o alone. Banks 4 to 7 stay ordered through m_h. Does a t_a 9 wait on PE let the check pass?

PsumBankConflict on PSUM bank 0: rows_act (src/beit/tail.py line 69) copies banks 0 and 1 on Activation for tiles 0 to 4, and q_mlp.up_pe (src/qwen/mlp.py line 21) writes bank u % 2 on PE. Before the first matmul of unit 0 its waits are the gate/up loads and m_o, which dve increments, so none follows the last Activation copy of bank 0. rows_pe for tile 4 waits for t_a 7, which leaves the copy of tile 4, in bank 0, unordered. Before the change, sp waited for t_a 9 and then raised end1, the value under which done= of the first section listed its memory, PSUM included. The merge in src/main.py and the removed waits in src/sections/first.py set it off. The count is 2 squares, 2 outputs and 5 rows, so t_a 9.

~~~diff
--- a/src/sections/second.py
+++ b/src/sections/second.py
@@ -7,6 +7,7 @@
 from src.star import norm as s_norm
 Q, S = q_mlp.M, s_mlp.M
 def pe(k):
+    k.nc.tensor.wait_ge(k.sem["t_a"], 9)
     q_mlp.up_pe(k, 0, lambda: q_oproj.sum_pe(k, 1))
     q_oproj.square_pe(k, 1)
     q_mlp.up_pe(k, 1)
~~~

PE waits for the fifth rows_act copy before it writes bank 0 or 1, so the named conflict should go away. Activation reaches these copies ahead of its second-section work, so no deadlock is expected. The kernel likely passes.

~~~text
tile_stack_beit_qwen317_starcoder3.py: 37 modules, 1740 lines
Relative error of output 0 in the simulator: 3.366e-03
Relative error of output 1 in the simulator: 4.791e-03
Relative error of output 2 in the simulator: 5.373e-03
1 passed
~~~

The fix was run again with one part left out at a time (lines of the changed kernel):
- src/qwen/load.py:33: needed; without it: E   AssertionError: relative error 2.029363e-01 > 2e-2 in output 1
- src/qwen/load.py:36: needed; without it: E   concourse.bass_interp.WorkerRaceCondition: Worker process crashed during simulation: 6 (exit code 1), 7 (exit code 1)
- src/sections/second.py:10: needed; without it: E   concourse.bass_interp.WorkerRaceCondition: Worker process crashed during simulation: 1 (exit code 1), 2 (exit code 1), 3 (exit code 1), 4 (exit code 1), 5 (exit code 1), 6 (exit code 1), 7 (exit c

## Why

The change fails on two unordered uses of PSUM banks. In src/qwen/load.py, gains_dve copies bank 1, while the PE turn in src/beit/oproj.py writes it after waiting for a_in, which does not follow the copy; the first run named this pair. Merging the sections also removed end1 with its t_a 9 wait, so q_mlp.up_pe wrote bank 0 unordered after rows_act in src/beit/tail.py; the second run named that pair. With the gains in bank 3 and a t_a 9 wait on PE, the check passed.

The first try slipped in expecting a likely pass without end1: m_o, incremented by dve, does not follow the last Activation copy of bank 0.

In these runs, reusing a bank failed where nothing ordered the PE write after another engine's read, and held where o_d 1 or t_a 9 did.

Read before the verdict: src/beit/ln1.py:1-80, src/beit/ln1.py:64-102, src/common/consts.py:1-61, src/beit/fold.py:1-56, src/beit/attn.py:1-80, src/beit/oproj.py:1-80, src/beit/plan.py:1-25, src/beit/attn.py:76-82, src/beit/oproj.py:80-97, src/common/kit.py:1-22, src/common/clock.py:1-4.
